# Will this change to a Trainium2 kernel pass its check?

The kernel runs 3 model parts in a row (pe, gru, lumina) on the 8 cores of one Trainium2 chip. It is written with Tile and Bass and kept as a source tree under src/, which a build step joins into one file. The check builds it, runs it in the instruction-level simulator with the race detector on, and compares the outputs with a reference. The source before the change passes.

## The change

~~~diff
--- a/src/common/banks.py
+++ b/src/common/banks.py
@@ -16,10 +16,10 @@
     ("norm0", (1, 2), "att", "att", ("max", "max_first", "own")),
     ("wo1", (0,), "wo", "wo", ()),
     ("norm1", (1, 2), "wo", "wo", ()),
-    ("up0", (3, 4), "wo", "wo", ()),
+    ("up0", (3, 4, 0, 1), "wo", "up", ("wo1", "norm1")),
     ("wo2", (5,), "wo", "wo", ()),
     ("norm2", (6, 7), "wo", "wo", ()),
-    ("up", (0, 1, 2, 3, 6, 7, 4, 5), "up", "up", ()),
+    ("up", (2, 5, 6, 7), "up", "up", ()),
     ("down", (0, 1, 2, 3), "down", "down", ()),
     ("rows0", (4, 7), "gru_out", "gru_out", ()),
     ("gate_rx", (0, 1), "gru", "gru", ()),
--- a/src/common/norm.py
+++ b/src/common/norm.py
@@ -1,4 +1,3 @@
-from src.common import consts
 from src.common.names import ACT, ALU, P
 def sums(k, parts, bank, n):
     for i, part in enumerate(parts):
@@ -43,15 +42,12 @@
         k.pool.after(self.line, self.squared)
         self.gained = k.pool.chain(nc.gpsimd.tensor_mul(self.c, self.c, self.wide(gain)))
     def root(self):
-        k, nc = self.k, self.k.nc
-        k.dve.after(k.pe, sums(k, [(self.sq[:, i], self.line, self.squared) for i in range(self.chunks)], self.banks[1], self.n))
-        total = k.sb.bank(self.banks[1])[:, 0 : self.n]
-        rs = self.rs[:, 0]
-        k.pool.after(k.dve, k.dve.mark(nc.vector.tensor_scalar(out=rs, in0=total, scalar1=1.0 / self.width, scalar2=self.eps, op0=ALU.mult, op1=ALU.add)))
-        self.rooted = k.pool.chain(consts.inverse_root(k, rs, self.n))
+        total = sums(self.k, [(self.sq[:, i], self.line, self.squared) for i in range(self.chunks)], self.banks[1], self.n)
+        self.rooted = root(self.k, self.banks[1], self.n, total, self.width, self.eps, self.rs[:, 1], self.rs[:, 0])
     def finish(self, out, bias):
         k, nc = self.k, self.k.nc
-        k.dve.after(k.pool, self.rooted)
+        k.dve.after(k.pool, self.gained)
+        k.dve.after(k.act, self.rooted)
         k.dve.chain(nc.vector.tensor_mul(self.c, self.c, self.row(self.rs[:, 0])))
         return k.dve.mark(nc.vector.tensor_add(out, self.c, self.wide(bias)))
 def split_norm(k, x_mark, x, total, c, sq, ln, rstd, chunks, n, width, eps, banks, out, gain, parts, follow):
--- a/src/pe/layer.py
+++ b/src/pe/layer.py
@@ -56,7 +56,6 @@
     projected.beside[5] = lambda: read.append(mod.keep(k, k.mod))
     attention.run(k, projected, s, after_maxes, read)
     (own, first_tokens), read = own, read[0]
-    tables.use(k, tables.GELU)
     k.x.off(k.sp, "mix2")
     k.stream.each(down[6:], 6, 2)
     k.stream.each(down_last, 4, 8, [(k.pe, k.mod)])
--- a/src/pe/mlp.py
+++ b/src/pe/mlp.py
@@ -12,29 +12,35 @@
         k.stream.wait(k.pe, f"w_up{j // 4}")
     w = k.sb.w_up[:, j // 4, c, (j % 4) * P : (j % 4 + 1) * P]
     return k.nc.tensor.matmul(out, lhsT=w, rhs=rhs[:, c], start=start, stop=(c == KC - 1), skip_group_check=True)
+def first_outs(k, part):
+    ps, each = k.sb.bank(BANKS_FIRST[part]), HC // 4
+    return [(each * part + i, ps[:, i * FIRST : (i + 1) * FIRST]) for i in range(each)]
 def first_part(k, part, ready):
-    ps, h2, each = k.sb.bank(BANKS_FIRST[part % 2]), k.sb.pe_h2a, HC // 4
     for pair in ready:
         k.pe.after(*pair)
-    outs = [(each * part + i, ps[:, i * FIRST : (i + 1) * FIRST]) for i in range(each)]
-    for i, (j, out) in enumerate(outs):
+    for i, (j, out) in enumerate(first_outs(k, part)):
         for c in range(KC):
-            inst = product(k, j, c, out, h2, i + c == 0)
-    k.act.after(k.pe, k.pe.mark(inst))
-    for j, out in outs:
-        inst = gelu(k, j, slice(0, FIRST), out)
-    return k.act, k.act.mark(inst)
+            inst = product(k, j, c, out, k.sb.pe_h2a, i + c == 0)
+    return k.pe.mark(inst)
 def up(k, ready, parts):
     nc, sb = k.nc, k.sb
-    act, free = {}, {BANKS.index(bank): pair for bank, pair in zip(BANKS_FIRST, parts[2:])}
+    act, early = {}, [(part, *out) for part in range(4) for out in first_outs(k, part)]
+    def take_early():
+        part, j, out = early.pop(0)
+        k.act.after(k.pe, parts[part])
+        gelu(k, j, slice(0, FIRST), out)
+    for _ in range(HC // 4):
+        take_early()
     k.pe.after(*ready)
     for j in range(HC):
-        ps = sb.bank(BANKS[j % 8])[:, 0 : OWN - FIRST]
-        k.pe.after(*free.get(j, (k.act, act.get(j - 8))))
+        ps = sb.bank(BANKS[j % 4])[:, 0 : OWN - FIRST]
+        k.pe.after(k.act, act.get(j - 4))
         for c in range(KC):
             inst = product(k, j, c, ps, sb.pe_h2, c == 0)
         k.act.after(k.pe, k.pe.mark(inst))
         act[j] = k.act.mark(gelu(k, j, slice(FIRST, OWN), ps))
+        if early:
+            take_early()
         if j % 4 == 3:
             k.up_done[j // 4] = k.pe.n
     bias = sb.v_bdls[:, :].unsqueeze(2).broadcast_to([P, KC, OWN])
@@ -54,7 +60,7 @@
     k.dve.after(k.dve, x2_mark)
     for m in range(NOW):
         ps = sb.bank(BANKS_DOWN[m % 4])[:, 0:OWN]
-        k.pe.after(k.act, act[24 + m % 4])
+        k.pe.after(k.act, act[HC // 2])
         k.pe.after(k.dve, y.get(m - 4))
         for j in range(HC):
             if m == 0:
--- a/src/pe/output.py
+++ b/src/pe/output.py
@@ -1,4 +1,4 @@
-from src.common import banks, norm, vectors
+from src.common import banks, consts, norm, tables, vectors
 from src.common.names import ALU, P
 from src.pe.attention import LAST
 from src.pe.config import CHUNKS, EPS, FIRST, KC, OWN, WIDTH
@@ -33,7 +33,7 @@
         else:
             c, late = (sb.pe_c, sb.pe_cb)[j - 1], slice(at - FIRST, at - FIRST + n)
             self.c, self.xb, sq, rs, self.h2 = c[:, :, :], sb.pe_x2b[:, :, late], sb.pe_sq[:, :, late], sb.pe_rstd[:, :, late], sb.pe_h2[:, :, late]
-        self.norm = norm.Stepwise(k, line, self.x, self.xb, self.c, sq, rs, WIDTH, EPS, banks.of(f"norm{j}"))
+        self.norm = norm.Stepwise(k, line, self.x, self.xb, self.c, sq, rs, WIDTH, consts.eps(k, EPS), banks.of(f"norm{j}"))
     def products(self, chunks=range(KC), free=()):
         k, sb = self.k, self.k.sb
         k.x.arrived(k.pe, f"mix{self.j}")
@@ -78,9 +78,10 @@
         k.pe.after(*pair)
     third.sums()
     second.finish()
-    parts.append(part(2, (parts[0],)))
+    parts.append(part(2, ()))
     third.root()
+    tables.use(k, tables.GELU)
     done = third.finish()
-    parts.append(part(3, (parts[1],)))
+    parts.append(part(3, ()))
     return done, parts
 
--- a/src/pe/plan.py
+++ b/src/pe/plan.py
@@ -39,13 +39,13 @@
     ("pe_x2b0", A0 + 27328, (P, 8, FIRST), BF, "att", "att"),
     ("pe_sq0", A0 + 42080, (P, 8, FIRST), BF, "att", "wo"),
     ("pe_h2a", A0 + 43104, (P, 8, FIRST), BF, "att", "wo"),
-    ("pe_rs0", A0 + 52224, (P, 1, FIRST), F32, "att", "wo"),
+    ("pe_rs0", A0 + 52224, (P, 2, FIRST), F32, "att", "wo"),
     ("pe_x2b", A0 + 5120, (P, 8, 96), BF, "wo", "wo"),
     ("pe_c", A0 + 7680, (P, 8, 64), F32, "wo", "wo"),
     ("pe_cb", A0 + 11776, (P, 8, 32), F32, "wo", "wo"),
     ("pe_sq", A0 + 12800, (P, 8, 96), BF, "wo", "wo"),
     ("pe_h2", A0 + 15360, (P, 8, 96), BF, "wo", "up"),
-    ("pe_rstd", A0 + 17920, (P, 1, 96), F32, "wo", "wo"),
+    ("pe_rstd", A0 + 17920, (P, 2, 96), F32, "wo", "wo"),
     ("pe_hid", A0 + 29184, (P, 32, 160), BF, "wo", "l_wo"),
     ("pe_y0", A0 + 19200, (P, 8, 160), BF, "down", "l_wo"),
     ("pe_y0n", A0 + 21760, (P, 2, 1024), BF, "down", "l_wo"),
~~~

## Review

The change moves the layer-norm root of the pe part to another engine and reshuffles banks for the MLP. This look asks which banks each phase holds in src/common/banks.py and how its intervals are declared.

~~~text
$ cat -n src/common/banks.py | sed -n '1,80p'
1	from src.common.stages import STAGES
2	ROWS = (
3	    ("tile", (0, 1), "start", "qkv", ()),
4	    ("q", (2,), "start", "qkv", ()),
5	    ("k", (3,), "start", "qkv", ()),
6	    ("pair", (4, 5), "start", "qkv", ()),
7	    ("v", (6,), "start", "qkv", ()),
8	    ("spare", (7,), "start", "qkv", ()),
9	    ("max", (0, 1, 2), "att", "att", ()),
10	    ("max_first", (1, 2, 3, 4), "att", "att", ("max",)),
11	    ("score", (3, 4, 5), "att", "att", ("max_first",)),
12	    ("out", (6, 7), "att", "att", ()),
13	    ("mod", (5,), "att", "att", ("score",)),
14	    ("own", (1, 2), "att", "att", ("max", "max_first")),
15	    ("wo0", (0,), "att", "att", ("max",)),
16	    ("norm0", (1, 2), "att", "att", ("max", "max_first", "own")),
17	    ("wo1", (0,), "wo", "wo", ()),
18	    ("norm1", (1, 2), "wo", "wo", ()),
19	    ("up0", (3, 4), "wo", "wo", ()),
20	    ("wo2", (5,), "wo", "wo", ()),
21	    ("norm2", (6, 7), "wo", "wo", ()),
22	    ("up", (0, 1, 2, 3, 6, 7, 4, 5), "up", "up", ()),
23	    ("down", (0, 1, 2, 3), "down", "down", ()),
24	    ("rows0", (4, 7), "gru_out", "gru_out", ()),
25	    ("gate_rx", (0, 1), "gru", "gru", ()),
26	    ("gate_z", (2, 3), "gru", "gru", ()),
27	    ("gate_h", (4,), "gru", "gru", ()),
28	    ("state", (5, 6), "down", "gru", ()),
29	    ("warm_gru", (7,), "gru", "gru", ()),
30	    ("shift", (7, 3), "gru", "gru", ("gate_z", "warm_gru")),
31	    ("angles", (1,), "gru", "gru", ("gate_rx",)),
32	    ("late", (1, 3), "gru", "gru_out", ("gate_rx", "gate_z", "shift", "angles")),
33	    ("norm_x", (0, 2), "gru_out", "l_in", ()),
34	    ("rows1_late", (5,), "gru_out", "l_in", ()),
35	    ("down_last", (5,), "l_in", "l_in", ("rows1_late",)),
36	    ("warm_in", (3,), "l_in", "l_in", ()),
37	    ("pack", (0, 1, 2), "l_qkv", "l_qkv", ()),
38	    ("mean", (3, 4), "l_qkv", "l_qkv", ()),
39	    ("l_v", (6, 7), "l_qkv", "l_qkv", ()),
40	    ("l_score", (0, 1, 2), "l_att", "l_att", ()),
41	    ("l_max", (3, 4, 5), "l_att", "l_att", ()),
42	    ("l_out", (3, 4, 5), "l_att", "l_att", ("l_max",)),
43	    ("l_row", (6, 7), "l_att", "l_att", ()),
44	    ("warm_att", (7,), "l_att", "l_att", ("l_row",)),
45	    ("early", (7,), "l_att", "l_att", ("l_row", "warm_att")),
46	    ("part", (0, 1, 2, 6), "l_wo", "l_wo", ()),
47	    ("sum", (7, 0), "l_wo", "l_wo", ("part",)),
48	    ("rows1_early", (2,), "l_wo", "l_wo", ("part",)),
49	    ("l_norm", (3, 4), "l_wo", "l_wo", ()),
50	    ("warm_wo2", (5,), "l_wo", "l_wo", ()),
51	    ("down_late", (5,), "l_wo", "l_wo", ("warm_wo2",)),
52	    ("shift2", (6,), "l_wo", "l_wo", ("part",)),
53	    ("rows0_late", (6,), "l_wo", "l_wo", ("part", "shift2")),
54	    ("gate", (0, 2), "l_ff", "l_ff", ()),
55	    ("gated", (1, 6), "l_ff", "l_ff", ()),
56	    ("part2", (3, 4, 5, 7), "l_down", "l_down", ()),
57	    ("sum2", (0, 6), "l_down", "l_down", ()),
58	    ("rows2", (1, 2, 3, 4), "l_down", "l_down", ("part2",)),
59	)
60	def checked(rows):
61	    stage, table = STAGES.index, {}
62	    for i, (name, banks, first, last, _) in enumerate(rows):
63	        for other, others, a, b, _ in rows[:i]:
64	            meet = stage(first) <= stage(b) and stage(a) <= stage(last) and set(banks) & set(others)
65	            assert not meet or other in rows[i][4], (other, name)
66	        table[name] = banks
67	    return table
68	TABLE = checked(ROWS)
69	def of(name):
70	    banks = TABLE[name]
71	    return banks[0] if len(banks) == 1 else banks
~~~

The table shows up0 as (3, 4, 0, 1) would overlap wo1 (0) and norm1 (1, 2), both listed as allowed, while up as (2, 5, 6, 7) takes banks of norm1, wo2 and norm2. This look asks how src/pe/output.py orders the third and fourth first parts against wo1 and norm1.

~~~text
$ cat -n src/pe/output.py | sed -n '1,80p'
1	from src.common import banks, norm, vectors
2	from src.common.names import ALU, P
3	from src.pe.attention import LAST
4	from src.pe.config import CHUNKS, EPS, FIRST, KC, OWN, WIDTH
5	BANKS_OWN = banks.of("own")
6	class Own:
7	    def __init__(self, k, batch, free):
8	        self.k = k
9	        batch.done(k.pe)
10	        k.pe.after(*free)
11	    def calls(self):
12	        return [lambda i=i: self.quarter(i) for i in range(4)]
13	    def quarter(self, i):
14	        k, nc, sb, half = self.k, self.k.nc, self.k.sb, i // 2
15	        ps = sb.bank_bf(BANKS_OWN[half])[:, 0 : 4 * OWN].rearrange("p (k t) -> p k t", k=4)
16	        for c in (2 * i, 2 * i + 1):
17	            nc.tensor.transpose(ps[:, c % 4, 0:P], sb.pe_xo[:, 0, c * P : (c + 1) * P], sb.k_ident[:, :])
18	            inst = nc.tensor.transpose(ps[:, c % 4, P:OWN], sb.pe_xo[:, 1, c * P : (c + 1) * P], sb.k_ident[:, 0:32])
19	        if i % 2:
20	            k.dve.after(k.pe, k.pe.mark(inst))
21	            k.dve.after(k.pool, k.cols)
22	            rows = slice(4 * half, 4 * half + 4)
23	            bias = sb.v_bols[:, rows].unsqueeze(2).broadcast_to([P, 4, OWN])
24	            self.mark = k.dve.mark(nc.vector.tensor_tensor(out=sb.pe_x2e[:, rows], in0=ps, in1=bias, op=ALU.add))
25	class Tokens:
26	    def __init__(self, k, j, line):
27	        sb, (_, _, _, _, n, at) = k.sb, CHUNKS[j]
28	        self.k, self.j, self.line, self.cols = k, j, line, slice(at, at + n)
29	        self.bank = sb.bank(banks.of(f"wo{j}"))[:, 0 : KC * n].rearrange("p (m t) -> p m t", t=n)
30	        self.x = sb.pe_x2e[:, :, self.cols]
31	        if j == 0:
32	            self.c, self.xb, sq, rs, self.h2 = sb.pe_c0[:, :, :], sb.pe_x2b0[:, :, :], sb.pe_sq0[:, :, :], sb.pe_rs0[:, :, :], sb.pe_h2a[:, :, :]
33	        else:
34	            c, late = (sb.pe_c, sb.pe_cb)[j - 1], slice(at - FIRST, at - FIRST + n)
35	            self.c, self.xb, sq, rs, self.h2 = c[:, :, :], sb.pe_x2b[:, :, late], sb.pe_sq[:, :, late], sb.pe_rstd[:, :, late], sb.pe_h2[:, :, late]
36	        self.norm = norm.Stepwise(k, line, self.x, self.xb, self.c, sq, rs, WIDTH, EPS, banks.of(f"norm{j}"))
37	    def products(self, chunks=range(KC), free=()):
38	        k, sb = self.k, self.k.sb
39	        k.x.arrived(k.pe, f"mix{self.j}")
40	        for i in range(2):
41	            k.stream.wait(k.pe, f"w_o{i}")
42	        for pair in free:
43	            k.pe.after(*pair)
44	        for m in chunks:
45	            for r in range(KC):
46	                w = sb.w_o[:, r, m * P : (m + 1) * P]
47	                inst = k.nc.tensor.matmul(self.bank[:, m], lhsT=w, rhs=sb.pe_mixall[:, r, self.cols], start=m + r == 0, stop=r == KC - 1, skip_group_check=True)
48	        if KC - 1 in chunks:
49	            self.projected = k.pe.mark(inst)
50	    def residual(self, x_mark):
51	        k, nc = self.k, self.k.nc
52	        k.dve.after(k.pe, self.projected)
53	        k.dve.after(k.dve, x_mark)
54	        k.dve.chain(nc.vector.tensor_mul(self.c, self.bank, self.norm.wide(vectors.col(k, "pe_ls_a", 0, KC))))
55	        self.mark = k.dve.mark(nc.vector.tensor_add(self.x, self.c, self.x))
56	        self.line.after(k.dve, self.mark)
57	        self.rounded = self.line, self.line.mark((nc.scalar.copy if self.line is k.act else nc.vector.tensor_copy)(self.xb, self.x))
58	    def sums(self):
59	        self.norm.sums(self.mark, self.rounded, vectors.col(self.k, "pe_g_m", 0, KC))
60	    def root(self):
61	        self.norm.root()
62	    def finish(self):
63	        return self.k.dve, self.norm.finish(self.h2, vectors.col(self.k, "pe_b_m", 0, KC))
64	def run(k, s, x_mark, first, part):
65	    second, third, parts = Tokens(k, 1, k.act), Tokens(k, 2, k.act), []
66	    scores = s.score_ring.read[s.score_ring.count - 1]
67	    ready = first.finish()
68	    second.products(free=[(k.dve, first.mark)])
69	    second.residual(x_mark)
70	    parts.append(part(0, (ready, scores)))
71	    second.sums()
72	    third.products(free=[scores])
73	    k.wo_done = third.projected
74	    third.residual(x_mark)
75	    parts.append(part(1, ()))
76	    second.root()
77	    for pair in s.kept[LAST]:
78	        k.pe.after(*pair)
79	    third.sums()
80	    second.finish()
~~~

This look asks what src/common/norm.py does for root, sums and Stepwise before the change, including what the module function root orders.

~~~text
$ cat -n src/common/norm.py | sed -n '1,80p'
1	from src.common import consts
2	from src.common.names import ACT, ALU, P
3	def sums(k, parts, bank, n):
4	    for i, part in enumerate(parts):
5	        mark = sum_part(k, part, bank, n, i == 0, i == len(parts) - 1)
6	    return mark
7	def sum_part(k, part, bank, n, first, last):
8	    rows, line, mark = part
9	    k.pe.after(line, mark)
10	    inst = k.nc.tensor.matmul(k.sb.bank(bank)[:, 0:n], lhsT=k.sb.k_ones[:, :], rhs=rows, start=first, stop=last)
11	    return k.pe.mark(inst) if last else 0
12	def root(k, bank, n, mark, width, eps, ln, rstd):
13	    nc = k.nc
14	    k.act.after(k.pe, mark)
15	    m = k.act.mark(nc.scalar.activation(out=ln, in_=k.sb.bank(bank)[:, 0:n], func=ACT.Ln, scale=1.0 / width, bias=eps))
16	    k.act.after(k.act, m)
17	    m = k.act.mark(nc.scalar.activation(out=rstd, in_=ln, func=ACT.Exp, scale=-0.5))
18	    return m
19	def finish(steps):
20	    while True:
21	        try:
22	            next(steps)
23	        except StopIteration as end:
24	            return end.value
25	class Stepwise:
26	    def __init__(self, k, line, x, xb, c, sq, rs, width, eps, banks):
27	        self.k, self.line, self.x, self.xb, self.c, self.sq, self.rs = k, line, x, xb, c, sq, rs
28	        self.width, self.eps, self.banks, self.chunks, self.n = width, eps, banks, x.shape[1], x.shape[2]
29	    def row(self, ap):
30	        return ap.unsqueeze(1).broadcast_to([P, self.chunks, self.n])
31	    def wide(self, column):
32	        return column.unsqueeze(2).broadcast_to([P, self.chunks, self.n])
33	    def sums(self, x_mark, ready, gain):
34	        k, nc = self.k, self.k.nc
35	        total = sums(k, [(self.xb[:, i], *ready) for i in range(self.chunks)], self.banks[0], self.n)
36	        k.dve.after(k.pe, total)
37	        k.dve.after(k.dve, x_mark)
38	        mean = self.row(k.sb.bank(self.banks[0])[:, 0 : self.n])
39	        centred = k.dve.mark(nc.vector.scalar_tensor_tensor(out=self.c, in0=mean, scalar=-1.0 / self.width, in1=self.x, op0=ALU.mult, op1=ALU.add))
40	        self.line.after(k.dve, centred)
41	        inst = nc.vector.tensor_mul(self.sq, self.c, self.c) if self.line is k.dve else nc.scalar.activation(out=self.sq, in_=self.c, func=ACT.Square)
42	        self.squared = self.line.mark(inst)
43	        k.pool.after(self.line, self.squared)
44	        self.gained = k.pool.chain(nc.gpsimd.tensor_mul(self.c, self.c, self.wide(gain)))
45	    def root(self):
46	        k, nc = self.k, self.k.nc
47	        k.dve.after(k.pe, sums(k, [(self.sq[:, i], self.line, self.squared) for i in range(self.chunks)], self.banks[1], self.n))
48	        total = k.sb.bank(self.banks[1])[:, 0 : self.n]
49	        rs = self.rs[:, 0]
50	        k.pool.after(k.dve, k.dve.mark(nc.vector.tensor_scalar(out=rs, in0=total, scalar1=1.0 / self.width, scalar2=self.eps, op0=ALU.mult, op1=ALU.add)))
51	        self.rooted = k.pool.chain(consts.inverse_root(k, rs, self.n))
52	    def finish(self, out, bias):
53	        k, nc = self.k, self.k.nc
54	        k.dve.after(k.pool, self.rooted)
55	        k.dve.chain(nc.vector.tensor_mul(self.c, self.c, self.row(self.rs[:, 0])))
56	        return k.dve.mark(nc.vector.tensor_add(out, self.c, self.wide(bias)))
57	def split_norm(k, x_mark, x, total, c, sq, ln, rstd, chunks, n, width, eps, banks, out, gain, parts, follow):
58	    nc = k.nc
59	    k.dve.after(k.pe, total)
60	    k.dve.after(k.dve, x_mark)
61	    mean = k.sb.bank(banks[0])[:, 0:n].unsqueeze(1).broadcast_to([P, chunks, n])
62	    centred = k.dve.chain(nc.vector.scalar_tensor_tensor(out=c, in0=mean, scalar=-1.0 / width, in1=x, op0=ALU.mult, op1=ALU.add))
63	    k.act.after(k.dve, centred)
64	    squared = k.act.mark(nc.scalar.activation(out=sq, in_=c, func=ACT.Square))
65	    for i, part in enumerate(parts):
66	        wide = gain[:, part].unsqueeze(2).broadcast_to([P, part.stop - part.start, n])
67	        follow(i, k.dve.mark(nc.vector.tensor_mul(out[:, part], c[:, part], wide)))
68	    yield
69	    return root(k, banks[1], n, sums(k, [(sq[:, i], k.act, squared) for i in range(chunks)], banks[1], n), width, eps, ln, rstd)
~~~

The lines of output.py and norm.py show that PE waits for the residual of wo1 through the rounded copy, and for the centred read of norm1 through the square, both before the third part is called. This look asks how mlp.py orders its products, Gelu reads and banks.

~~~text
$ cat -n src/pe/mlp.py | sed -n '1,80p'
1	from src.common import banks, vectors
2	from src.common.names import ACT, ALU, P
3	from src.pe.config import FIRST, HIDDEN, KC, OWN
4	from src.pe.plan import DN_COLS
5	HC = HIDDEN // P
6	BANKS, BANKS_FIRST, BANKS_DOWN = banks.of("up"), banks.of("up0"), banks.of("down")
7	NOW = DN_COLS // P
8	def gelu(k, j, cols, ps):
9	    return k.nc.scalar.activation(out=k.sb.pe_hid[:, j, cols], in_=ps, func=ACT.Gelu_apprx_tanh, bias=vectors.col(k, "pe_b_up", j), scale=1.0)
10	def product(k, j, c, out, rhs, start):
11	    if j % 4 == 0 and c == 0:
12	        k.stream.wait(k.pe, f"w_up{j // 4}")
13	    w = k.sb.w_up[:, j // 4, c, (j % 4) * P : (j % 4 + 1) * P]
14	    return k.nc.tensor.matmul(out, lhsT=w, rhs=rhs[:, c], start=start, stop=(c == KC - 1), skip_group_check=True)
15	def first_part(k, part, ready):
16	    ps, h2, each = k.sb.bank(BANKS_FIRST[part % 2]), k.sb.pe_h2a, HC // 4
17	    for pair in ready:
18	        k.pe.after(*pair)
19	    outs = [(each * part + i, ps[:, i * FIRST : (i + 1) * FIRST]) for i in range(each)]
20	    for i, (j, out) in enumerate(outs):
21	        for c in range(KC):
22	            inst = product(k, j, c, out, h2, i + c == 0)
23	    k.act.after(k.pe, k.pe.mark(inst))
24	    for j, out in outs:
25	        inst = gelu(k, j, slice(0, FIRST), out)
26	    return k.act, k.act.mark(inst)
27	def up(k, ready, parts):
28	    nc, sb = k.nc, k.sb
29	    act, free = {}, {BANKS.index(bank): pair for bank, pair in zip(BANKS_FIRST, parts[2:])}
30	    k.pe.after(*ready)
31	    for j in range(HC):
32	        ps = sb.bank(BANKS[j % 8])[:, 0 : OWN - FIRST]
33	        k.pe.after(*free.get(j, (k.act, act.get(j - 8))))
34	        for c in range(KC):
35	            inst = product(k, j, c, ps, sb.pe_h2, c == 0)
36	        k.act.after(k.pe, k.pe.mark(inst))
37	        act[j] = k.act.mark(gelu(k, j, slice(FIRST, OWN), ps))
38	        if j % 4 == 3:
39	            k.up_done[j // 4] = k.pe.n
40	    bias = sb.v_bdls[:, :].unsqueeze(2).broadcast_to([P, KC, OWN])
41	    k.dve.after(*ready)
42	    k.x2_moved = k.dve.mark(nc.vector.tensor_tensor(out=sb.pe_x2[:, :, :], in0=sb.pe_x2e[:, :, :], in1=bias, op=ALU.add))
43	    return act, k.x2_moved
44	def output_chunk(k, y, m, ps, mark):
45	    k.dve.after(k.pe, mark)
46	    y[m] = k.dve.mark(
47	        k.nc.vector.scalar_tensor_tensor(
48	            out=k.sb.pe_y0[:, m], in0=ps, scalar=vectors.col(k, "pe_ls_m", m), in1=k.sb.pe_x2[:, m], op0=ALU.mult, op1=ALU.add
49	        )
50	    )
51	def down(k, act, x2_mark, follow):
52	    nc, sb = k.nc, k.sb
53	    y = {}
54	    k.dve.after(k.dve, x2_mark)
55	    for m in range(NOW):
56	        ps = sb.bank(BANKS_DOWN[m % 4])[:, 0:OWN]
57	        k.pe.after(k.act, act[24 + m % 4])
58	        k.pe.after(k.dve, y.get(m - 4))
59	        for j in range(HC):
60	            if m == 0:
61	                k.pe.after(k.act, act[j])
62	                if j % 4 == 0:
63	                    k.stream.wait(k.pe, f"w_dn{j // 4}")
64	            inst = nc.tensor.matmul(ps, lhsT=sb.w_dn[:, j, m * P : (m + 1) * P], rhs=sb.pe_hid[:, j], start=(j == 0), stop=(j == HC - 1))
65	        output_chunk(k, y, m, ps, k.pe.mark(inst))
66	        follow(m, y[m])
67	    k.down_done = k.pe.n
68	    return y
69	def late_chunk(k, m, bank):
70	    ps, cols = k.sb.bank(bank)[:, 0:OWN], slice((m - NOW) * P, (m - NOW + 1) * P)
71	    k.stream.wait(k.pe, "w_dn_last")
72	    for j in range(HC):
73	        inst = k.nc.tensor.matmul(ps, lhsT=k.sb.w_dn_last[:, j, cols], rhs=k.sb.pe_hid[:, j], start=(j == 0), stop=(j == HC - 1))
74	    return ps, k.pe.mark(inst)
75	class RowsOf:
76	    def __init__(self, k, y, banks):
77	        self.k, self.y = k, y
78	        self.a, self.b = k.sb.bank_bf(banks[0]), k.sb.bank_bf(banks[1])[0:32]
79	    def turn(self, chunks):
80	        k, sb = self.k, self.k.sb
~~~

The lines of mlp.py put early Gelu q after act[q-8] and before act[q], so the down reads of pe_hid have a wait; act[16] follows the last read of bank 0. This look asks how src/pe/layer.py sequences attention, the table switch that the change removes, the streams and mlp.up with its ready pair.

~~~text
$ cat -n src/pe/layer.py | sed -n '1,80p'
1	from src.common import consts, tables, vectors
2	from src.common.lines import Batch
3	from src.gru import layer as gru_layer
4	from src.lumina import layer as lumina_layer
5	from src.lumina import load as lumina_load
6	from src.lumina import mod
7	from src.pe import attention, first, load, mlp, output
8	from src.pe.config import TILES
9	class Loads:
10	    def __init__(self, k):
11	        tc = k.tc
12	        self.early, self.late, self.consts, self.qkv = (Batch(tc, n) for n in ("early", "late", "consts", "qkv"))
13	        self.angles, self.own = Batch(tc, "angles"), Batch(tc, "own")
14	        self.x = [Batch(tc, f"x{t}") for t in range(TILES)]
15	def start(k):
16	    loads = Loads(k)
17	    load.x_and_weights(k, loads.x, loads.qkv)
18	    consts.load(k, loads.consts)
19	    tables.use(k, tables.GATES)
20	    vectors.load_early(k, loads.early)
21	    load.angles(k, loads.angles)
22	    k.pid = k.nc.partition_id()
23	    for key, out, in_ in lumina_load.mod_weights(k):
24	        k.stream.push(key, out, in_)
25	    vectors.load_late(k, loads.late)
26	    return loads
27	def run(k):
28	    nc, sb = k.nc, k.sb
29	    loads = start(k)
30	    loads.x[TILES - 1].done(k.sp)
31	    down, down_last = load.down_weights(k)
32	    for key, out, in_ in (*load.output_weights(k), *load.up_weights(k)):
33	        k.stream.push(key, out, in_)
34	    projected, s = first.run(k, loads)
35	    own, read = [], []
36	    def load_behind_projections():
37	        k.sp.after(k.pe, projected.last)
38	        k.sp.after(k.pe, projected.turns[2, 0].turned)
39	        k.sp.after(k.dve, projected.turns[2, 0].raw)
40	        k.pool.after(k.dve, projected.turns[2, 0].raw)
41	        k.sp.after(k.pool, k.pool.mark(nc.gpsimd.memset(sb.pe_xo[:, 1], 0.0)))
42	        load.own_rows(k, loads.own)
43	        k.stream.each(down[:6], 3, 2)
44	    projected.late[2] = load_behind_projections
45	    def after_maxes():
46	        own.append(output.Own(k, loads.own, s.wide.read[s.wide.count - 1]))
47	        t, free = output.Tokens(k, 0, k.dve), [s.narrow.read[s.narrow.count - 1]]
48	        own.append(t)
49	        products = [lambda m=m: t.products(range(m, m + 2), free) for m in range(0, 8, 2)]
50	        none = lambda: None
51	        return [*own[0].calls(), *products, lambda: t.residual(own[0].mark), none, none, t.sums, none, none, t.root]
52	    def columns(*blocks):
53	        k.mod = mod.columns(k, projected.silu, blocks)
54	    for i in range(5):
55	        projected.beside[i] = lambda i=i: columns(*range(2 * i, min(2 * i + 2, 9)))
56	    projected.beside[5] = lambda: read.append(mod.keep(k, k.mod))
57	    attention.run(k, projected, s, after_maxes, read)
58	    (own, first_tokens), read = own, read[0]
59	    tables.use(k, tables.GELU)
60	    k.x.off(k.sp, "mix2")
61	    k.stream.each(down[6:], 6, 2)
62	    k.stream.each(down_last, 4, 8, [(k.pe, k.mod)])
63	    h2, parts = output.run(k, s, own.mark, first_tokens, lambda i, ready: mlp.first_part(k, i, ready))
64	    mod.send(k, read, [h2])
65	    act, x2_mark = mlp.up(k, h2, parts)
66	    tables.use(k, tables.GATES)
67	    for line in (k.act, k.dve):
68	        k.x.departed(line, k.x.so_far())
69	        k.x.off(line, "mix2")
70	    gru_layer.prefetch(k, lumina_load.projection_weights(k))
71	    lumina_layer.prefetch_early(k)
72	    k.gains = mod.gains(k)
73	    entry = gru_layer.Entry(k, gru_layer.small_loads(k, [(k.pe, k.up_done[0])]))
74	    angles = lumina_layer.Angles(k)
75	    y = mlp.down(k, act, x2_mark, entry.chunk)
76	    return y, entry, angles
~~~

This look asks where tables.use, inverse_root and consts.eps are defined and called, and where the function root of norm is called, throughout src.

~~~text
$ grep -rnE 'tables\.|def use|def eps|consts\.eps|inverse_root|norm\.root|Stepwise|k_eps' src
src/pe/norm.py:21:    s.roots[t] = k.pool.mark(consts.inverse_root(k, rs, 1))
src/pe/output.py:36:        self.norm = norm.Stepwise(k, line, self.x, self.xb, self.c, sq, rs, WIDTH, EPS, banks.of(f"norm{j}"))
src/pe/output.py:61:        self.norm.root()
src/pe/layer.py:19:    tables.use(k, tables.GATES)
src/pe/layer.py:59:    tables.use(k, tables.GELU)
src/pe/layer.py:66:    tables.use(k, tables.GATES)
src/pe/attention.py:116:    tables.use(k, tables.ATTENTION)
src/gru/layer.py:33:    tables.use(k, tables.ATTENTION)
src/schedule.py:64:        tables.use(k, tables.SILU)
src/common/norm.py:25:class Stepwise:
src/common/norm.py:51:        self.rooted = k.pool.chain(consts.inverse_root(k, rs, self.n))
src/common/tables.py:5:def use(k, name):
src/common/consts.py:8:    ("k_eps", 3232, (P, 2), F32, "start", "end"),
src/common/consts.py:29:        inst = nc.gpsimd.memset(sb.k_eps[:, i : i + 1], eps)
src/common/consts.py:31:def eps(k, value):
src/common/consts.py:33:    return k.sb.k_eps[:, at : at + 1]
src/common/consts.py:34:def inverse_root(k, x, n, rows=P):
src/lumina/output.py:45:        consts.eps(k, EPS), BANKS_NORM, sb.l_h2[:, :, :], sb.l_g2[:, :], PARTS, gather,
src/lumina/project.py:31:    m = norm.root(k, BANKS_MEAN[i % 2], TOKENS, mean, 1, consts.eps(k, EPS), sb.l_ln[:, i], sb.l_rs[:, i])
src/lumina/plan.py:74:MIDDLE_USE = ("k_mats", "k_eps", "v_cols", "w_dn_last", "pe_hid", "pe_x2", "pe_y0", "pe_y0n", "g_yT", "g_y1", "l_mod", "l_g2", "l_recv", "l_x2", "l_xT", "l_x2b", "l_c", "l_sq2", "l_rstd", "l_h2", "l_h2all", "l_rsall", "l_w_gate", "l_w_up", "l_sh2", "l_bgu")
src/lumina/enter.py:24:    root = norm.root(k, BANKS_NORM[1], n, total, GRU_WIDTH, consts.eps(k, EPS), sb.l_rx[:, 1], sb.l_rx[:, 0])
~~~

This look asks who shares the grown bytes of pe_rs0 and pe_rstd in src/pe/plan.py.

~~~text
$ cat -n src/pe/plan.py | sed -n '1,80p'
1	from src.common.names import BF, F32, P
2	from src.pe.config import FIRST
3	W_QKV, W_O, W_UP, W_DN, A0 = 4096, 10240, 26624, 92160, 157696
4	X_TILES = W_DN + 45056
5	DN_COLS = 6 * P
6	ROWS = (
7	    ("w_qkv", W_QKV, (P, 3, 8, P), BF, "start", "qkv"),
8	    ("w_o", W_O, (P, 8, 1024), BF, "start", "wo"),
9	    ("w_up", W_UP, (P, 8, 8, 512), BF, "start", "up"),
10	    ("w_dn_last", W_DN, (P, 32, 2 * P), BF, "att", "l_wo"),
11	    ("w_dn", W_DN + 16384, (P, 32, DN_COLS), BF, "att", "down"),
12	    ("pe_x", X_TILES, (P, 10, 1024), BF, "start", "qkv"),
13	    ("pe_hT", A0, (P, 8, 1280), BF, "start", "qkv"),
14	    ("pe_hn", W_DN + 32768, (P, 4, 1024), BF, "start", "qkv"),
15	    ("pe_qb", A0 + 20736, (P, 2, 2, 512), BF, "start", "qkv"),
16	    ("pe_t1", A0 + 26624, (P, 2, 512), BF, "start", "qkv"),
17	    ("pe_t2", W_DN + 40960, (P, 2, 512), BF, "start", "qkv"),
18	    ("pe_cvb", A0 + 28672, (P, P), F32, "start", "qkv"),
19	    ("pe_qa", A0 + 29184, (P, 2, 1280), BF, "start", "att"),
20	    ("pe_ka", A0 + 34304, (P, 2, 1280), BF, "start", "att"),
21	    ("pe_va", A0 + 39424, (P, 10, 2, 66), BF, "start", "att"),
22	    ("pe_cosT", A0 + 44544, (P, 1280), BF, "start", "qkv"),
23	    ("pe_sinT", A0 + 47104, (P, 1280), BF, "start", "qkv"),
24	    ("pe_mixall", A0 + 49664, (P, 8, 160), BF, "start", "wo"),
25	    ("v_bqkv", A0 + 53504, (1, 3, P), BF, "start", "qkv"),
26	    ("pe_angn", A0 + 52224, (P, 2, 10, 32), BF, "start", "qkv"),
27	    ("pe_angx", W_DN + 43008, (P, 8, 2, 32, 2), BF, "start", "qkv"),
28	    ("pe_PT0", A0, (P, 10, 512), BF, "att", "att"),
29	    ("pe_PT1", A0 + 10240, (P, 10, 512), BF, "att", "att"),
30	    ("pe_m2", A0 + 20480, (P, 2, 4, 2), F32, "att", "att"),
31	    ("pe_m1", A0 + 20608, (P, 2, 4), BF, "att", "att"),
32	    ("pe_mixt", A0 + 20672, (P, 4, P), BF, "att", "att"),
33	    ("pe_rl", A0 + 21696, (P, 2, 4), F32, "att", "att"),
34	    ("pe_mix", A0 + 24768, (P, 8, 160), BF, "att", "wo"),
35	    ("pe_xo", A0 + 44544, (P, 2, 1024), BF, "att", "att"),
36	    ("pe_x2e", W_QKV, (P, 8, 160), F32, "att", "up"),
37	    ("pe_x2", A0, (P, 8, 160), F32, "up", "l_wo"),
38	    ("pe_c0", A0 + 21728, (P, 8, FIRST), F32, "att", "wo"),
39	    ("pe_x2b0", A0 + 27328, (P, 8, FIRST), BF, "att", "att"),
40	    ("pe_sq0", A0 + 42080, (P, 8, FIRST), BF, "att", "wo"),
41	    ("pe_h2a", A0 + 43104, (P, 8, FIRST), BF, "att", "wo"),
42	    ("pe_rs0", A0 + 52224, (P, 1, FIRST), F32, "att", "wo"),
43	    ("pe_x2b", A0 + 5120, (P, 8, 96), BF, "wo", "wo"),
44	    ("pe_c", A0 + 7680, (P, 8, 64), F32, "wo", "wo"),
45	    ("pe_cb", A0 + 11776, (P, 8, 32), F32, "wo", "wo"),
46	    ("pe_sq", A0 + 12800, (P, 8, 96), BF, "wo", "wo"),
47	    ("pe_h2", A0 + 15360, (P, 8, 96), BF, "wo", "up"),
48	    ("pe_rstd", A0 + 17920, (P, 1, 96), F32, "wo", "wo"),
49	    ("pe_hid", A0 + 29184, (P, 32, 160), BF, "wo", "l_wo"),
50	    ("pe_y0", A0 + 19200, (P, 8, 160), BF, "down", "l_wo"),
51	    ("pe_y0n", A0 + 21760, (P, 2, 1024), BF, "down", "l_wo"),
52	)
~~~

pe_rs0 would grow into pe_angn bytes (start to qkv), pe_rstd would end at 17920 plus 2*96*4, below pe_y0. The grep showed tables.use in attention.py line 116, layer.py lines 19, 59 and 66, gru/layer.py line 33 and schedule.py line 64. This look asks which set each table name stands for and which engine instruction use issues.

~~~text
$ cat -n src/common/tables.py | sed -n '1,40p'
1	ATTENTION = "natural_log_exp_and_others"
2	GELU = "gelu_apprx_tanh_and_others"
3	GATES = "sigmoid_and_others"
4	SILU = "silu_and_others"
5	def use(k, name):
6	    k.nc.scalar.preload_act_table_set(name)
~~~

The grep placed eps and inverse_root in src/common/consts.py lines 31 and 34. This look asks which values k_eps holds and which engine writes it.

~~~text
$ cat -n src/common/consts.py | sed -n '1,60p'
1	import numpy as np
2	import ml_dtypes
3	from src.common.names import ALU, BF, F32, P
4	ROWS = (
5	    ("k_mats", 0, (P, 4, P), BF, "start", "end"),
6	    ("k_minus", 1024, (P, P), BF, "start", "end"),
7	    ("k_neghalf", 3200, (P, 1), F32, "start", "end"),
8	    ("k_eps", 3232, (P, 2), F32, "start", "end"),
9	    ("k_32th", 3968, (P, 1), BF, "start", "end"),
10	)
11	EPS_COLS = (1e-5, 1e-6)
12	def tables():
13	    ident, turn, head = np.eye(P), np.zeros((P, P)), np.zeros((P, P))
14	    for i in range(0, P, 2):
15	        turn[i + 1, i], turn[i, i + 1] = -1.0, 1.0
16	    head[:64, :64] = head[64:, 64:] = 1.0 / 64
17	    return np.concatenate([ident, turn, head, np.ones((P, P))], axis=1).astype(ml_dtypes.bfloat16)
18	def name_matrices(sb):
19	    sb.k_ident, sb.k_turn, sb.k_head, sb.k_ones = (sb.k_mats[:, i] for i in range(4))
20	def load(k, batch):
21	    nc, sb = k.nc, k.sb
22	    packed = nc.inline_tensor(tables(), name="const_tables")
23	    minus = nc.inline_tensor((-np.eye(P)).astype(ml_dtypes.bfloat16), name="const_minus")
24	    batch.load(nc.scalar, sb.k_mats[:, :, :].rearrange("p a b -> p (a b)"), packed[:, :])
25	    batch.load(nc.scalar, sb.k_minus[:, :], minus[:, :])
26	    nc.gpsimd.memset(sb.k_neghalf[:, :], -0.5)
27	    nc.gpsimd.memset(sb.k_32th[:, :], 1 / 32)
28	    for i, eps in enumerate(EPS_COLS):
29	        inst = nc.gpsimd.memset(sb.k_eps[:, i : i + 1], eps)
30	    k.pool.chain(inst)
31	def eps(k, value):
32	    at = EPS_COLS.index(value)
33	    return k.sb.k_eps[:, at : at + 1]
34	def inverse_root(k, x, n, rows=P):
35	    return k.nc.gpsimd.tensor_tensor(out=x, in0=x, in1=k.sb.k_neghalf[0:rows, :].broadcast_to([rows, n]), op=ALU.pow)
~~~

k_eps is a Pool memset. This look asks in which order run in src/pe/attention.py issues the after_maxes steps, so that ACT Ln and Exp of the first root fall under a known table and behind known work.

~~~text
$ cat -n src/pe/attention.py | sed -n '80,159p'
80	    k.dve.chain(k.nc.vector.reciprocal(rec, out[:, :, 64]))
81	    wide = rec.unsqueeze(2).broadcast_to([P, tiles, 64])
82	    s.divided[job] = k.dve.mark(k.nc.vector.tensor_mul(sb.pe_mixt[:, 0:tiles, 64 * h : 64 * h + 64], out[:, :, 0:64], wide))
83	def turn(k, s, j):
84	    sb, tiles = k.sb, CHUNKS[j][3] // P
85	    k.pe.after(k.dve, s.divided[j, 1])
86	    for t in range(tiles):
87	        inst = k.nc.tensor.transpose(turned(k, j, t), sb.pe_mixt[:, t], sb.k_ident[:, :])
88	    s.turned[j] = k.pe.mark(inst)
89	def turned(k, j, t):
90	    bank, at = (BANKS_OUT[1 - t], 0) if j == LAST else (BANKS_OUT[1], t)
91	    return k.sb.bank_bf(bank)[:, at * P : (at + 1) * P]
92	def keep(k, s, j):
93	    sb, nc, (_, _, _, n, each, own) = k.sb, k.nc, CHUNKS[j]
94	    s.kept[j] = []
95	    parts = ((0, 1, k.act, nc.scalar.copy), (1, 1, k.dve, nc.vector.tensor_copy)) if j == LAST else ((0, n // P, k.act, nc.scalar.copy),)
96	    for t, tiles, line, copy in parts:
97	        owners = P // each
98	        src = k.sb.bank_bf(BANKS_OUT[1 - t])[:, 0 : tiles * P].rearrange("p (c w) -> p c w", w=each)
99	        line.after(k.pe, s.turned[j])
100	        s.kept[j].append((line, line.mark(copy(sb.pe_mix[:, owners * t : owners * (t + tiles), own : own + each], src))))
101	    for pair in s.kept[j]:
102	        k.pool.after(*pair)
103	    k.x.scatter(f"mix{j}", sb.pe_mixall[:, :, own : own + each], sb.pe_mix[:, :, own : own + each], apart=j == LAST)
104	def begin(k, p, n):
105	    for which in range(2):
106	        p.turns[0, which].hold(k.pe)
107	    k.pe.after(k.pool, p.blank)
108	    k.pe.after(k.act, n.copied[TILES - 1])
109	    return State(k)
110	def run(k, p, s, after_maxes, read):
111	    for i in (1, 2):
112	        p.turns[i, 1].hold(k.pe)
113	    for which in range(2):
114	        k.pe.after(k.act, p.raw[2, which])
115	    k.pe.after(*s.early_ring.read[s.early_ring.count - 1])
116	    tables.use(k, tables.ATTENTION)
117	    maxes = s.maxes
118	    units = [unit for job in JOBS for unit in units_of(job)]
119	    later, last = defaultdict(list), []
120	    for call in p.beside:
121	        maxes.pop(0)()
122	        call()
123	    k.pe.after(*s.wide_first.read[s.wide_first.count - 1])
124	    k.pe.after(k.dve, read[0])
125	    beside = len(maxes)
126	    for i in range(len(units) + 2 + TURN):
127	        if i < len(units):
128	            score(k, s, *units[i])
129	        if i in p.late:
130	            p.late[i]()
131	        while maxes and len(maxes) > beside - (i + 1 - WAIT) * beside / (len(units) - SPARE - WAIT):
132	            maxes.pop(0)()
133	            if not maxes:
134	                last = after_maxes()
135	        if last:
136	            last.pop(0)()
137	        if 2 <= i < len(units) + 2:
138	            job, t, tiles = units[i - 2]
139	            k.pe.after(k.dve, p.values[2])
140	            value(k, s, job, t, tiles)
141	            if t + tiles == TILES:
142	                later[i + DIVIDE].append(lambda job=job: divide(k, s, job))
143	                if job[1] == 1:
144	                    later[i + TURN] += [lambda j=job[0]: turn(k, s, j), lambda j=job[0]: keep(k, s, j)]
145	        for call in later[i]:
146	            call()
147	    for call in last:
148	        call()
149	    return s
~~~

consts.eps looks its value up in EPS_COLS (1e-5, 1e-6), so an EPS outside EPS_COLS would fail. This look asks what EPS, FIRST, OWN and CHUNKS are in src/pe/config.py.

~~~text
$ cat -n src/pe/config.py | sed -n '1,40p'
1	from src.common.names import CORES, P
2	TOKENS, WIDTH, HIDDEN = 1280, 1024, 4096
3	KC = WIDTH // P
4	TILES = TOKENS // P
5	OWN = TOKENS // CORES
6	EPS = 1e-5
7	SCALE = 0.125
8	CHUNKS = ((0, 4, 0, 512, 64, 0), (4, 4, 512, 512, 64, 64), (8, 2, 1024, 256, 32, 128))
9	FIRST = 64
10	def by_block(ap, chunk):
11	    _, blocks, at, n, _, _ = chunk
12	    return ap[:, at : at + n].rearrange("p (c i b) -> p i c b", c=CORES, i=blocks)
~~~

EPS is 1e-5 and sits in EPS_COLS. This look asks what src/pe/norm.py does with the Pool roots, since DVE waits on them could give ACT an order after the k_eps memset.

~~~text
$ cat -n src/pe/norm.py | sed -n '1,50p'
1	from src.common import consts
2	from src.common.warm import warm
3	from src.common.names import ALU
4	from src.pe.config import CHUNKS, EPS, KC
5	class Norm:
6	    def __init__(self):
7	        self.stats, self.roots, self.rows, self.turned, self.copied = {}, {}, {}, {}, {}
8	def stats(k, s, t, x_batch):
9	    nc, sb, slot = k.nc, k.sb, t % 3
10	    x = sb.pe_x[:, t]
11	    x_batch.done(k.dve)
12	    nc.vector.bn_stats(sb.v_st[:, slot, 0], x[:, 0:512])
13	    m = k.dve.mark(nc.vector.bn_stats(sb.v_st[:, slot, 1], x[:, 512:1024]))
14	    k.dve.after(k.dve, m)
15	    s.stats[t] = k.dve.mark(nc.vector.bn_aggr(sb.v_mv[:, slot], sb.v_st[:, slot].rearrange("p a b -> p (a b)")))
16	def rows(k, s, t):
17	    nc, sb, slot = k.nc, k.sb, t % 3
18	    rs = sb.v_rs[:, slot : slot + 1]
19	    k.pool.after(k.dve, s.stats[t])
20	    k.pool.chain(nc.gpsimd.tensor_scalar_add(rs, sb.v_mv[:, slot, 1:2], EPS))
21	    s.roots[t] = k.pool.mark(consts.inverse_root(k, rs, 1))
22	def scale(k, s, t):
23	    nc, sb, slot = k.nc, k.sb, t % 3
24	    k.dve.after(k.pool, s.roots[t])
25	    k.dve.after(k.dve, s.stats[t])
26	    k.dve.after(k.pe, s.turned.get(t - 4))
27	    s.rows[t] = k.dve.mark(
28	        nc.vector.tensor_scalar(out=sb.pe_hn[:, t % 4], in0=sb.pe_x[:, t], scalar1=sb.v_mv[:, slot, 0:1], scalar2=sb.v_rs[:, slot : slot + 1], op0=ALU.subtract, op1=ALU.mult)
29	    )
30	def turn(k, s, t, banks, spare, idle):
31	    nc, sb, bank = k.nc, k.sb, banks[t % 2]
32	    ps = sb.bank_bf(bank).rearrange("p (k t) -> p k t", k=KC)
33	    warm(k, spare, idle)
34	    k.pe.after(k.dve, s.rows[t])
35	    k.pe.after(k.act, s.copied.get(t - 2))
36	    for c in range(KC):
37	        inst = nc.tensor.transpose(ps[:, c], sb.pe_hn[:, t % 4, c:1024:KC], sb.k_ident[:, :])
38	    s.turned[t] = k.pe.mark(inst)
39	    first, blocks, at, n, _, _ = CHUNKS[min(t // 4, 2)]
40	    dst = sb.pe_hT[:, :, at : at + n].rearrange("p k (c i b) -> p k i c b", c=8, i=blocks)[:, :, t - first]
41	    k.act.after(k.pe, s.turned[t])
42	    s.copied[t] = k.act.mark(nc.scalar.copy(dst, ps.rearrange("p k (c b) -> p k c b", b=16)))
~~~

k_eps is followed by Pool roots, DVE rows, PE turns and ACT copies, so ACT is ordered. No hazard stays open except table membership of Square, weighed as likely fine.

## Verdict

1. The change moves the pe root from DVE and Pool to ACT Ln and Exp, delays early Gelu reads into up, and spreads up0 over banks 3, 4, 0, 1.
2. Bank 0, part 2: PE passed third.sums, whose wait on the rounded copy follows the second residual's read. Bank 1, part 3: second.root waited for the square, which follows the centred read.
3. Bank 2: ready of first.finish in part 0 covers the first Ln; h2 covers the later ones, and banks 5, 6, 7, before up.
4. down: part 2's last Gelu stands after act[15], before act[16], the guard of bank 0. Chunk q of pe_hid stands before act[q]; the m=0 loop waits to act[31], covering banks 1 to 3.
5. Bytes: pe_rs0 ends at 52224+512=52736, meeting pe_angn (qkv, finished before scores). pe_rstd ends at 17920+768=18688, below pe_y0; PT1 reads precede the PE sums that Ln awaits.
6. k_eps: memset, Pool roots, DVE rows, PE turns, ACT copies order it; EPS 1e-5 is in EPS_COLS.
7. Tables: Ln and Exp run under the attention set, each Gelu after the load; Square under it was not read, likely present.
8. Each wait names an earlier mark, so no cycle. The heaviest risk, act[HC // 2], holds.

Forecast: passes.

## The check

~~~text
tile_stack_pe_gru_lumina.py: 47 modules, 2345 lines
Relative error of output 0 in the simulator: 2.944e-03
Relative error of output 1 in the simulator: 4.072e-03
Relative error of output 2 in the simulator: 4.547e-03
1 passed
~~~

## What the pass rests on

The changed kernel passed the check, with errors of 2.944e-03, 4.072e-03 and 4.547e-03 on its three outputs. The wait on the ACT root in finish is taken away alone. Does DVE then read pe_rstd before Exp has written it?

The root now ends on ACT, whose Exp writes rs[:, 0], while DVE multiplies by that row in Stepwise.finish. The wait of DVE on self.rooted orders the two; the wait on self.gained covers Pool's product and nothing of Ln or Exp. In output.py third.finish follows third.root with the load of the Gelu table between them and second.finish follows third.sums, where PE waits for a mark of ACT older than the root of second, while the newer mark, that of the Square, is awaited by Pool and not by DVE. Without it DVE should read pe_rstd while its bytes still hold pe_PT1 values, and the run should stop there.

~~~diff
--- a/src/common/norm.py
+++ b/src/common/norm.py
@@ -47,7 +47,6 @@
     def finish(self, out, bias):
         k, nc = self.k, self.k.nc
         k.dve.after(k.pool, self.gained)
-        k.dve.after(k.act, self.rooted)
         k.dve.chain(nc.vector.tensor_mul(self.c, self.c, self.row(self.rs[:, 0])))
         return k.dve.mark(nc.vector.tensor_add(out, self.c, self.wide(bias)))
 def split_norm(k, x_mark, x, total, c, sq, ln, rstd, chunks, n, width, eps, banks, out, gain, parts, follow):
~~~

The build should succeed and the run should fail as a bad read: DVE's tensor_mul in finish should meet pe_rstd bytes last written through pe_PT1, likely worded as potentially conflicting, or else as a race with the Exp write.

~~~text
tile_stack_pe_gru_lumina.py: 47 modules, 2344 lines
E   concourse.bass_interp.WorkerRaceCondition: Worker process crashed during simulation: 1 (exit code 1), 2 (exit code 1), 3 (exit code 1), 4 (exit code 1), 5 (exit code 1), 6 (exit code 1), 8 (exit code 1)
E   Worker 1 raised bass_rust.RaceCondition: Single-core race (core 0)
E   READ(timed_kernel/pe_rs0_145) without proper synchronization with prior op WRITE(timed_kernel/pe_rs0_145) which is Activation instruction #94, but this READ is only synchronized with Activation instructions through #92.
E   Prior Instruction I-1835 : ACT Activation wait:S[line_act]>=90 out=[dt.float32@timed_kernel/pe_rs0_145_set:[[128, 128], [1, 64]]] in=[dt.float32@timed_kernel/pe_rs0_145_set+64:[[128, 128], [1, 64]], 0, -0.5, 0] func=ActivationFunctionType.Exp  update:S[line_act]++1 layer=timed_kernel
E   Current Instruction I-1870 : DVE TensorTensor wait:S[line_pool]>=48 out=[dt.float32@timed_kernel/pe_c0_141_set:[[512, 128], [1, 512]]] in=[dt.float32@timed_kernel/pe_c0_141_set:[[512, 128], [1, 512]], dt.float32@timed_kernel/pe_rs0_145_set:[[128, 128], [0, 8], [1, 64]]] op=AluOpType.mult  update:S[line_dve]++1 layer=timed_kernel
E   Prior WRITE AP: PhysicalAccessPattern(ap=[[128, 128], [1, 64]], offset=0, dtype=dt.float32, dynamic_ap_info=None, memref='timed_kernel/pe_rs0_145', memsetref='timed_kernel/pe_rs0_145_set', shape_register=None, bass_ap=None)
E   Current READ AP: PhysicalAccessPattern(ap=[[128, 128], [0, 8], [1, 64]], offset=0, dtype=dt.float32, dynamic_ap_info=None, memref='timed_kernel/pe_rs0_145', memsetref='timed_kernel/pe_rs0_145_set', shape_register=None, bass_ap=None)
E   Shadow view of prior WRITE:953
E   Shadow view of current READ:969
E   Prior Instruction Traceback:
E     File "test_sim_stack_pe_gru_lumina.py", line 1161, in test_tile_stack_pe_gru_lumina
E       _rtest()
E     File "test_sim_stack_pe_gru_lumina.py", line 867, in test_tile_stack_pe_gru_lumina
E       _ret = tile_stack_pe_gru_lumina_kernel(tc, ins, outs)
E     File "src/main.py:35, in tile_stack_pe_gru_lumina_kernel
E       schedule__run(k)
E     File "src/schedule.py:15, in schedule__run
E       schedule__stages(k)
E     File "src/schedule.py:21, in schedule__stages
E       y, entry, angles = pe_layer__run(k)
E     File "src/pe/layer.py:57, in pe_layer__run
E       pe_attention__run(k, projected, s, after_maxes, read)
E     File "src/pe/attention.py:136, in pe_attention__run
E       last.pop(0)()
E     File "src/pe/output.py:61, in root
E       self.norm.root()
E     File "src/common/norm.py:46, in root
E       self.rooted = common_norm__root(self.k, self.banks[1], self.n, total, self.width, self.eps, self.rs[:, 1], self.rs[:, 0])
E     File "src/common/norm.py:16, in common_norm__root
E       m = k.act.mark(nc.scalar.activation(out=rstd, in_=ln, func=common_names__ACT.Exp, scale=-0.5))
E   Current Instruction Traceback:
E     File "test_sim_stack_pe_gru_lumina.py", line 1161, in test_tile_stack_pe_gru_lumina
E       _rtest()
E     File "test_sim_stack_pe_gru_lumina.py", line 867, in test_tile_stack_pe_gru_lumina
E       _ret = tile_stack_pe_gru_lumina_kernel(tc, ins, outs)
E     File "src/main.py:35, in tile_stack_pe_gru_lumina_kernel
E       schedule__run(k)
E     File "src/schedule.py:15, in schedule__run
E       schedule__stages(k)
E     File "src/schedule.py:21, in schedule__stages
...
E     File "src/common/norm.py:50, in finish
E       k.dve.chain(nc.vector.tensor_mul(self.c, self.c, self.row(self.rs[:, 0])))
E   caused by RuntimeError: in instruction I-1870: OpDebugInfo(OpDebugInfoData { op_name: None, tensorizer_id: None, filename: Some("tile_stack_pe_gru_lumina.py"), lineno: Some(660), bass_funcname: Some("common_norm__Stepwise.finish"), kernel_name: Some("test_tile_stack_pe_gru_lumina:timed_kernel"), 
E   (The other workers' errors are in this exception's `raised`, and on stderr.)
1 failed
~~~

## Why

In src/common/norm.py the root of Stepwise now ends with an Exp on ACT that writes rs, and finish makes DVE wait for self.rooted before it multiplies by that row. With that wait alone removed, the run ended in RaceCondition on pe_rs0: the Exp was Activation #94, while the DVE read was synchronized only through #92. The runs do not isolate the bank moves, the delayed Gelu reads or the guard act[HC // 2].

The forecast of that run named pe_rstd; the printed race is on pe_rs0, the tile of the first tokens.

Before the change and in the passing version, finish had DVE wait for the mark of the engine that wrote rs last, Pool and then ACT, and without the ACT wait the check reported a race.

Read before the verdict: src/common/banks.py:1-80, src/pe/output.py:1-80, src/common/norm.py:1-80, src/pe/mlp.py:1-80, src/pe/layer.py:1-80, src/pe/plan.py:1-80, src/common/tables.py:1-40, src/common/consts.py:1-60, src/pe/attention.py:80-159, src/pe/config.py:1-40, src/pe/norm.py:1-50.
